# Will this change to a Trainium2 kernel pass its check?

The kernel runs 3 model parts in a row (eva02, sana, gemma270) on the 8 cores of one Trainium2 chip. It is written with Tile and Bass and kept as a source tree under src/, which a build step joins into one file. The check builds it, runs it in the instruction-level simulator with the race detector on, and compares the outputs with a reference. The source before the change passes.

## The change

~~~diff
--- a/src/sana/attend.py
+++ b/src/sana/attend.py
@@ -31,12 +31,10 @@
     for n in range(3):
         env.rows.open(c.ones, ar.bank(5 + n)[:, 0:CHUNK], "s_b_o", cols(n))
         nc.tensor.matmul(ar.bank(5 + n)[:, 0:CHUNK], c.ident, t["y"][:, cols(n)], start=False, stop=False)
-    spin(nc, s, ar, 4, c.ident, t["hT_s"][:].rearrange("p a b -> p (a b)")[:, 0:512], 8, [])
-def gather_states(env, s, t, free):
+    spin(nc, s, ar, 4, c.ident, t["hT_s"][:].rearrange("p a b -> p (a b)")[:, 0:512], 3, [])
+def gather_states(env, s, t):
     nc, ar, bd = env.nc, env.arena, t["bd"]
     ps = ar.bank(3)[:, 0:297].rearrange("p (j f) -> p j f", f=33)
-    for w in free:
-        s.pe.wait(*w)
     p = s.pe.sig(accumulate(nc, s, ar.bank(3)[:, 0:297], [(env.consts.ident, t["every"][:, r, :]) for r in range(8)]))
     got = []
     for q in range(4):
@@ -46,7 +44,7 @@
         for dst, src in ((bd[r, :, q * 32:q * 32 + 32], ps[r, :, 0:32]), (bd[r, :, 128 + q:129 + q], ps[r, :, 32:33])):
             n = lane.sig(nc.vector.tensor_copy(dst, src) if lane is s.dve else nc.scalar.copy(dst, src))
         got.append((lane, n))
-    spin(nc, s, ar, 4, env.consts.ident, t["hT_s"][:].rearrange("p a b -> p (a b)")[:, 0:512], 8, free)
+    spin(nc, s, ar, 4, env.consts.ident, t["hT_s"][:].rearrange("p a b -> p (a b)")[:, 0:512], 5, [])
     return got
 def mix(env, s, t, q, bd):
     nc, ar = env.nc, env.arena
--- a/src/sana/enter.py
+++ b/src/sana/enter.py
@@ -15,7 +15,7 @@
     norm.chunk(x[:, 0:128])
     norm.chunk(x[:, 512:1024], (s.dve, b))
     norm.finish()
-    spin(nc, s, ar, 7, env.consts.ident, t["hidT"][:, 0, 0:4, :].rearrange("p a b -> p (a b)"), 14, [])
+    spin(nc, s, ar, 7, env.consts.ident, t["hidT"][:, 0, 0:4, :].rearrange("p a b -> p (a b)"), 7, [])
     s.pe.wait(s.dve, b)
     for n in range(3):
         env.rows.open(env.consts.ones, ar.bank(n)[:, 0:CHUNK], "s_b_k", cols(n))
--- a/src/sana/layer.py
+++ b/src/sana/layer.py
@@ -1,19 +1,16 @@
 from src.common.ops import ADD
 from src.eva02 import hidden
 from src.gemma270 import cache, hand
-from src.common.warm import spin
 from src.sana import attend, enter, mlp
 from src.sana.config import CHUNK, cols
 def attention(env, s, t):
     q = attend.query(env, s, t)
     attend.open_residual(env, s, t)
-    free = cache.turn_keys(env, s, t, 2, [3, 4], lanes=(s.act, s.dve))
-    bd = attend.gather_states(env, s, t, free)
+    bd = attend.gather_states(env, s, t)
     env.stream.lift("states", s, s.pe, s.pe.n)
     mx = attend.mix(env, s, t, q, bd)
     norm = mlp.out_projection(env, s, t, mx)
-    free = cache.turn_keys(env, s, t, 3, [0, 1, 2])
-    mlp.second_norm(env, s, t, norm, free)
+    mlp.second_norm(env, s, t, norm)
     s.uses(*(t[n] for n in ("xh_s", "hT_s", "every", "qT", "bd", "mix_s", "mixT", "rden", "y")))
     s.uses(env.consts.half, env.vec_b.cols, env.rows.tile)
 def enter_section(env, t, ex, loads):
@@ -32,9 +29,9 @@
         nc.scalar.preload_act_table_set("gelu_apprx_tanh_and_others")
         up, down, x3 = [], [], mlp.keep_residual(env, s, t)
         own = mlp.up(env, s, t, 0, t["h2T_s"], up, (0, 1, 2), [], False)
-        spin(nc, s, env.arena, 4, env.consts.ident, t["h2T_s"][:, 0:4, :].rearrange("p a b -> p (a b)"), 3, [])
+        keys = [x for i in (2, 3) for x in cache.turn_keys(env, s, t, i, [6, 7], x3[1:], lanes=(s.dve,))]
         par = mlp.up(env, s, t, 1, t["h2T_s_par"], up, (3, 4, 5), [x3[2]], True)
-        done = mlp.down(env, s, t, 1, down, (6, 7, 0), par, False, [own[3]])
+        done = mlp.down(env, s, t, 1, down, (6, 7, 0), par, False, [own[3]] + keys)
         for n in range(3):
             lane = (s.dve, s.act, s.dve)[n]
             lane.wait(s.pe, done[n])
--- a/src/sana/mlp.py
+++ b/src/sana/mlp.py
@@ -17,11 +17,11 @@
     norm.finish()
     spin(nc, s, ar, 0, env.consts.ident, t["mixT"][:].rearrange("p a b -> p (a b)")[:, 0:512], 7, [])
     return norm
-def second_norm(env, s, t, norm, free):
+def second_norm(env, s, t, norm):
     nc, ar, xh, v = env.nc, env.arena, t["xh_s"], env.vec_b
     q = [norm.apply(xh[:, cols(n)], ar.bank(5 + n)[:, 0:CHUNK]) for n in range(3)]
     tiles = [(xh[:, k * 128:k * 128 + 128], q[k // 3], v("s_g_m", k), v("s_b_m", k), t["h2T_s"][:, k, :]) for k in range(9)]
-    got = Turner(nc, s, ar, env.consts.ident, tiles, [3, 4, 0, 1, 2], free, lanes=(s.act, s.dve)).all()
+    got = Turner(nc, s, ar, env.consts.ident, tiles, [3, 4, 0, 1, 2], lanes=(s.act, s.dve)).all()
     s.hold(*q[2], ar.pairs[2], ar.pairs[3])
     for i, bank in enumerate((3, 4, 0, 1, 2)):
         s.hold(*got[min(2 * i + 1, 8)], ar.pairs[bank // 2], t["h2T_s"])
--- a/src/schedule.py
+++ b/src/schedule.py
@@ -20,13 +20,12 @@
     st.add(gemma_loads.keys(g, 1))
     st.add(sana[:5])
     st.fence("stats")
-    st.add(sana[5:9])
+    st.add(sana[5:15])
+    st.fence("states")
+    st.add(sana[15:17])
     st.add(gemma_loads.keys(g, 2))
-    st.add(sana[9:12])
     st.add(gemma_loads.keys(g, 3))
-    st.add(sana[12:15])
-    st.fence("states")
-    st.add(sana[15:])
+    st.add(sana[17:])
     st.add(gemma_loads.weights(g))
 def run(env, outs):
     add_loads(env)
~~~

## Review

The diff moves cache.turn_keys from the attention stage into the MLP stage, with banks 6 and 7, waits x3[1:] and one lane. This asks where turn_keys is defined and where else it is called.

~~~text
$ grep -rnE 'turn_keys|keep_residual|gather_states|second_norm' src
src/sana/layer.py:10:    free = cache.turn_keys(env, s, t, 2, [3, 4], lanes=(s.act, s.dve))
src/sana/layer.py:11:    bd = attend.gather_states(env, s, t, free)
src/sana/layer.py:15:    free = cache.turn_keys(env, s, t, 3, [0, 1, 2])
src/sana/layer.py:16:    mlp.second_norm(env, s, t, norm, free)
src/sana/layer.py:33:        up, down, x3 = [], [], mlp.keep_residual(env, s, t)
src/sana/mlp.py:20:def second_norm(env, s, t, norm, free):
src/sana/mlp.py:28:def keep_residual(env, s, t):
src/sana/enter.py:78:    cache.turn_keys(env, s, t, 1, [4, 5], lanes=(s.act,))
src/sana/attend.py:35:def gather_states(env, s, t, free):
src/gemma270/cache.py:11:def turn_keys(env, s, t, i, banks, free=(), lanes=None):
src/eva02/layer.py:22:        s.hold_all(cache.turn_keys(env, s, t, 0, [2, 3], lanes=(s.act, s.dve)), env.arena.pairs[1])
src/eva02/mlp_in.py:31:def second_norm(env, s, t, norm):
src/eva02/mlp_in.py:44:    second_norm(env, s, t, out_projection(env, s, t))
~~~

The grep placed turn_keys at src/gemma270/cache.py:11, with calls for chunks 0 and 1 elsewhere and chunks 2 and 3 in src/sana/layer.py. This asks what it reads and writes, what it waits for, and what it returns.

~~~text
$ cat -n src/gemma270/cache.py | sed -n '1,60p'
1	from src.gemma270.loads import KEY_TILES
2	def load_values(env, s, t, lane, n):
3	    nc = env.nc
4	    nc.sync.wait_ge(lane.sem, n)
5	    for b in range(2):
6	        src = env.ins["gemma270_v_past"][b, 0].rearrange("(p t) e -> p t e", p=128)
7	        for a in range(0, 17, 6):
8	            tiles = slice(a, min(a + 6, 17))
9	            nc.sync.dma_start(out=t["V"][:, b, tiles], in_=src[:, tiles]).then_inc(env.sem("values"), 16)
10	    s.uses(t["V"])
11	def turn_keys(env, s, t, i, banks, free=(), lanes=None):
12	    nc, ar = env.nc, env.arena
13	    b, t0, t1 = KEY_TILES[i]
14	    load, w = env.stream.take(s)
15	    lanes, read, n = lanes or (s.act,), {}, 0
16	    for j in range(2):
17	        for a in range(t0, t1, 4):
18	            z, bank, lane = min(a + 4, t1), banks[n % len(banks)], lanes[n % len(lanes)]
19	            for x in read.get(bank, free):
20	                s.pe.wait(*x)
21	            for k in range(a, z):
22	                v = nc.tensor.transpose(ar.bank16(bank)[:, (k - a) * 128:(k - a) * 128 + 128], w[:, k - t0, j * 128:j * 128 + 128], env.consts.ident)
23	            p = s.pe.sig(v)
24	            lane.wait(s.pe, p)
25	            dst, src = t["KT"][:, b, j, a * 128:z * 128], ar.bank16(bank)[:, 0:(z - a) * 128]
26	            read[bank] = [(lane, lane.sig(nc.scalar.copy(dst, src) if lane is s.act else nc.vector.tensor_copy(dst, src)))]
27	            n += 1
28	    env.stream.give(s, load, p)
29	    s.uses(t["KT"])
30	    return [x for r in read.values() for x in r]
~~~

Lines 14 and 28 of src/gemma270/cache.py take a load from env.stream and give it back, so the load order in src/schedule.py matters; line 18 to 20 apply free to the first use of each bank. This asks where the stream's take, give, fence and lift are defined and called.

~~~text
$ grep -rnE 'def (take|give|fence|lift|add|issue|pump|keys|weights|loads)\b|stream\.(take|lift|fence|give)|KEY_TILES|class .*Stream' src
src/sana/layer.py:12:    env.stream.lift("states", s, s.pe, s.pe.n)
src/sana/layer.py:53:            env.stream.give(s, n, done[2])
src/sana/mlp.py:10:    loads = [env.stream.take(s) for _ in range(3)]
src/sana/mlp.py:16:        env.stream.give(s, n, p)
src/sana/mlp.py:40:            loads.append(env.stream.take(s))
src/sana/mlp.py:48:            env.stream.give(s, loads[k // 2][0], n)
src/sana/mlp.py:65:            loads.append(env.stream.take(s))
src/sana/enter.py:38:            load, w = env.stream.take(s)
src/sana/enter.py:45:            env.stream.give(s, load, done[-1] if u == 2 else s.pe.sig(v))
src/sana/loads.py:4:def loads(g):
src/sana/attend.py:8:    loads = [env.stream.take(s) for _ in range(3)]
src/sana/attend.py:26:        env.stream.give(s, n, p)
src/common/stream.py:5:class Stream:
src/common/stream.py:13:    def add(self, loads):
src/common/stream.py:15:    def fence(self, name):
src/common/stream.py:17:    def lift(self, name, s, lane, count):
src/common/stream.py:32:    def pump(self, s, upto=None, after=None):
src/common/stream.py:54:    def take(self, s):
src/common/stream.py:60:    def give(self, s, n, count):
src/gemma270/mlp.py:22:    load, w = env.stream.take(s)
src/gemma270/mlp.py:30:    env.stream.give(s, load, done[1])
src/gemma270/mlp.py:39:    load, w = env.stream.take(s)
src/gemma270/mlp.py:44:    env.stream.give(s, load, p)
src/gemma270/project.py:18:    (a, wa), (b, wb), (c, wkv) = (env.stream.take(s) for _ in range(3))
src/gemma270/project.py:29:        env.stream.give(s, n, p_v)
src/gemma270/leave.py:8:    (a, wa), (b, wb) = env.stream.take(s), env.stream.take(s)
src/gemma270/leave.py:14:    env.stream.give(s, a, p)
src/gemma270/leave.py:15:    env.stream.give(s, b, p)
src/gemma270/cache.py:1:from src.gemma270.loads import KEY_TILES
src/gemma270/cache.py:13:    b, t0, t1 = KEY_TILES[i]
src/gemma270/cache.py:14:    load, w = env.stream.take(s)
src/gemma270/cache.py:28:    env.stream.give(s, load, p)
src/gemma270/loads.py:2:KEY_TILES = ((0, 0, 9), (0, 9, 17), (1, 0, 9), (1, 9, 17))
src/gemma270/loads.py:3:def keys(g, i):
src/gemma270/loads.py:4:    b, t0, t1 = KEY_TILES[i]
src/gemma270/loads.py:6:def weights(g):
src/eva02/gate.py:16:            loads[j] = [env.stream.take(s) for _ in range(2)]
src/eva02/gate.py:25:                env.stream.give(s, loads[j][i][0], done[i])
src/eva02/attention.py:19:    env.stream.lift("start", s, s.pe, pr.last)
src/eva02/loads.py:3:def loads(g):
(48 lines in all)
~~~

The definitions lie in src/common/stream.py, lines 5 to 60, and sana's own takers in src/sana/mlp.py, attend.py and enter.py. This asks how take, give, lift and pump order the loads, which slots a load overwrites, and what a take of a fenced load does.

~~~text
$ cat -n src/common/stream.py | sed -n '1,75p'
1	from src.common.arena import BF16, SLOTS, SLOT
2	class Load:
3	    def __init__(self, shape, parts):
4	        self.shape, self.parts = shape, parts
5	class Stream:
6	    def __init__(self, tc, arena):
7	        self.nc, self.arena = tc.nc, arena
8	        self.filled = [tc.alloc_semaphore(f"filled{i}") for i in range(SLOTS)]
9	        self.level = [0] * SLOTS
10	        self.slots = [arena.place(f"slot{i}", [128, SLOT // 2], BF16, "ring", i * SLOT) for i in range(SLOTS)]
11	        self.fences = {}
12	        self.loads, self.issued, self.taken, self.credit, self.target = [], 0, 0, {}, {}
13	    def add(self, loads):
14	        self.loads += loads
15	    def fence(self, name):
16	        self.fences[name] = len(self.loads)
17	    def lift(self, name, s, lane, count):
18	        del self.fences[name]
19	        self.pump(s, after=(lane, count))
20	    def slot(self, n):
21	        return self.slots[n % SLOTS]
22	    def view(self, n):
23	        shape = self.loads[n].shape
24	        size = 1
25	        for d in shape:
26	            size *= d
27	        flat = self.slot(n)[:, 0:size]
28	        if len(shape) == 1:
29	            return flat
30	        names = " ".join("abc"[:len(shape)])
31	        return flat.rearrange(f"p ({names}) -> p {names}", **dict(zip("abc", shape)))
32	    def pump(self, s, upto=None, after=None):
33	        if after:
34	            self.nc.sync.wait_ge(after[0].sem, after[1])
35	        while self.issued < min([upto or len(self.loads), len(self.loads), *self.fences.values()]):
36	            n = self.issued
37	            if n >= SLOTS:
38	                if n - SLOTS not in self.credit:
39	                    return
40	                lane, count = self.credit[n - SLOTS]
41	                if lane is not None:
42	                    self.nc.sync.wait_ge(lane.sem, count)
43	            view = self.view(n)
44	            for pick, src in self.loads[n].parts:
45	                self.nc.sync.dma_start(out=pick(view), in_=src).then_inc(self.filled[n % SLOTS], 16)
46	                self.level[n % SLOTS] += 16
47	            self.target[n] = self.level[n % SLOTS]
48	            s.hold(s.pe, max(s.pe.n, 1), self.slot(n))
49	            self.issued += 1
50	    def peek(self, n):
51	        return self.view(n)
52	    def landed(self, n):
53	        return self.filled[n % SLOTS], self.target[n]
54	    def take(self, s):
55	        n = self.taken
56	        self.taken += 1
57	        s.pe.wait_dma(self.filled[n % SLOTS], self.target[n])
58	        s.late.append((self.slot(n), lambda: n in self.credit))
59	        return n, self.view(n)
60	    def give(self, s, n, count):
61	        self.credit[n] = (s.pe, count)
62	        s.hold(s.pe, count, self.slot(n))
63	        self.pump(s)
64	    def settle(self):
65	        self.credit = {n: (None, 0) for n in self.credit}
66	def by_rows(src, k0, k1, pick=lambda v: v, cols=None, step=1):
67	    src = src[:, :] if cols is None else src[:, cols]
68	    out = []
69	    for k in range(k0, k1, step):
70	        n = min(step, k1 - k)
71	        part = src[k * 128:(k + n) * 128, :].rearrange("(k p) c -> p k c", k=n)
72	        out.append((lambda v, a=k - k0, b=k - k0 + n: pick(v)[:, a:b], part))
73	    return out
~~~

The grep for the stream's calls placed the takers of src/sana/mlp.py at lines 10, 40 and 65, and the first grep placed keep_residual at line 28. This asks which takes surround the moved key turns, what x3 holds, and what banks 6 and 7 carry.

~~~text
$ cat -n src/sana/mlp.py | sed -n '1,80p'
1	from src.common.linear import accumulate
2	from src.common.norm import RowNorm
3	from src.common.ops import ADD, FN
4	from src.common.turn import Turner
5	from src.common.warm import spin
6	from src.sana.config import CHUNK, EPS, HIDDEN_TILES, cols, width
7	def out_projection(env, s, t, mx):
8	    nc, ar = env.nc, env.arena
9	    norm = RowNorm(env, s, "s_m", EPS)
10	    loads = [env.stream.take(s) for _ in range(3)]
11	    for n in range(3):
12	        pairs = [(t["mixT"][:, k, :], loads[k // 3][1][:, k % 3, cols(n)]) for k in range(9)]
13	        p = s.pe.sig(accumulate(nc, s, ar.bank(5 + n)[:, 0:CHUNK], pairs, True, mx))
14	        norm.chunk(ar.bank(5 + n)[:, 0:CHUNK], (s.pe, p))
15	    for n, _ in loads:
16	        env.stream.give(s, n, p)
17	    norm.finish()
18	    spin(nc, s, ar, 0, env.consts.ident, t["mixT"][:].rearrange("p a b -> p (a b)")[:, 0:512], 7, [])
19	    return norm
20	def second_norm(env, s, t, norm, free):
21	    nc, ar, xh, v = env.nc, env.arena, t["xh_s"], env.vec_b
22	    q = [norm.apply(xh[:, cols(n)], ar.bank(5 + n)[:, 0:CHUNK]) for n in range(3)]
23	    tiles = [(xh[:, k * 128:k * 128 + 128], q[k // 3], v("s_g_m", k), v("s_b_m", k), t["h2T_s"][:, k, :]) for k in range(9)]
24	    got = Turner(nc, s, ar, env.consts.ident, tiles, [3, 4, 0, 1, 2], free, lanes=(s.act, s.dve)).all()
25	    s.hold(*q[2], ar.pairs[2], ar.pairs[3])
26	    for i, bank in enumerate((3, 4, 0, 1, 2)):
27	        s.hold(*got[min(2 * i + 1, 8)], ar.pairs[bank // 2], t["h2T_s"])
28	def keep_residual(env, s, t):
29	    out = []
30	    for n in range(3):
31	        out.append((s.act, s.act.sig(env.nc.scalar.copy(t["x3"][:, cols(n)], env.arena.bank(5 + n)[:, 0:CHUNK]))))
32	    s.hold(*out[2], t["x3"])
33	    return out
34	def up(env, s, t, tile, src, loads, banks, free, give):
35	    nc, ar, v, got = env.nc, env.arena, env.vec_b, []
36	    for w in free:
37	        s.pe.wait(*w)
38	    for k in range(9):
39	        if k % 2 == 0 and len(loads) < 5:
40	            loads.append(env.stream.take(s))
41	        w = loads[k // 2][1][:, k % 2]
42	        for m in list(range(8)) + ([11, 8, 9, 10] if k == 8 else [8, 9, 10, 11]):
43	            p = width(m)
44	            ps = ar.bank(banks[m // 4])[0:p, m % 4 * 128:m % 4 * 128 + 128]
45	            x = nc.tensor.matmul(ps, w[:, m * 128:m * 128 + p], src[:, k, :], start=k == 0 and m % 4 == 0, stop=k == 8 and m in (3, 7, 10))
46	        n = s.pe.sig(x)
47	        if give and (k % 2 or k == 8):
48	            env.stream.give(s, loads[k // 2][0], n)
49	    s.act.wait(s.pe, n)
50	    for m in range(HIDDEN_TILES):
51	        p = width(m)
52	        ps = ar.bank(banks[m // 4])[0:p, m % 4 * 128:m % 4 * 128 + 128]
53	        a = s.act.sig(nc.scalar.activation(out=t["hidT_s"][0:p, tile, m, :], in_=ps, func=FN.Gelu_apprx_tanh, bias=v("s_b_mup", m)[0:p], scale=1.0))
54	        got.append((s.act, a))
55	    return got
56	def down(env, s, t, tile, loads, banks, hid, bias, free):
57	    nc, ar, done = env.nc, env.arena, {}
58	    for w in free:
59	        s.pe.wait(*w)
60	    for n in range(3):
61	        if bias:
62	            env.rows.open(env.consts.ones, ar.bank(banks[n])[:, 0:CHUNK], "s_b_mdown", cols(n))
63	    for k in range(HIDDEN_TILES):
64	        if k % 3 == 0 and len(loads) < 4:
65	            loads.append(env.stream.take(s))
66	        if hid:
67	            s.pe.wait(*hid[k])
68	        p = width(k)
69	        for n in range(3):
70	            x = nc.tensor.matmul(ar.bank(banks[n])[:, 0:CHUNK], t["hidT_s"][0:p, tile, k, :], loads[k // 3][1][0:p, k % 3, cols(n)], start=not bias and k == 0, stop=k == 11)
71	            if k == 11:
72	                done[n] = s.pe.sig(x)
73	    return done
~~~

A take needs its load issued (stream.py line 57), a load needs the credit of load n minus SLOTS (lines 37 to 42), and own up keeps five loads until par up gives them (mlp.py lines 39 to 48). This asks for SLOTS and SLOT.

~~~text
$ grep -rnE 'SLOTS|SLOT\b|"ring"|"(KT|x3|every|hT_s|hidT_s|h2T_s|h2T_s_par|xh_s|mixT|hidT|bd|V)", *\[|fence\(|\.lift\(|pump\(' src
src/sana/layer.py:12:    env.stream.lift("states", s, s.pe, s.pe.n)
src/schedule.py:16:    st.fence("start")
src/schedule.py:22:    st.fence("stats")
src/schedule.py:28:    st.fence("states")
src/common/arena.py:3:SLOT, SLOTS = 7168, 14
src/common/arena.py:4:SIZES = {"consts": 6656, "rows": 5120, "cache": 34816, "land": 19520, "work": 46272, "ring": SLOTS * SLOT}
src/common/stream.py:1:from src.common.arena import BF16, SLOTS, SLOT
src/common/stream.py:8:        self.filled = [tc.alloc_semaphore(f"filled{i}") for i in range(SLOTS)]
src/common/stream.py:9:        self.level = [0] * SLOTS
src/common/stream.py:10:        self.slots = [arena.place(f"slot{i}", [128, SLOT // 2], BF16, "ring", i * SLOT) for i in range(SLOTS)]
src/common/stream.py:15:    def fence(self, name):
src/common/stream.py:19:        self.pump(s, after=(lane, count))
src/common/stream.py:21:        return self.slots[n % SLOTS]
src/common/stream.py:32:    def pump(self, s, upto=None, after=None):
src/common/stream.py:37:            if n >= SLOTS:
src/common/stream.py:38:                if n - SLOTS not in self.credit:
src/common/stream.py:40:                lane, count = self.credit[n - SLOTS]
src/common/stream.py:45:                self.nc.sync.dma_start(out=pick(view), in_=src).then_inc(self.filled[n % SLOTS], 16)
src/common/stream.py:46:                self.level[n % SLOTS] += 16
src/common/stream.py:47:            self.target[n] = self.level[n % SLOTS]
src/common/stream.py:53:        return self.filled[n % SLOTS], self.target[n]
src/common/stream.py:57:        s.pe.wait_dma(self.filled[n % SLOTS], self.target[n])
src/common/stream.py:63:        self.pump(s)
src/eva02/attention.py:19:    env.stream.lift("start", s, s.pe, pr.last)
src/eva02/hidden.py:46:                env.stream.lift("stats", s, s.pe, s.pe.n)
src/eva02/own_norm.py:15:    env.stream.pump(s, 1)
~~~

The stream hands out loads strictly in order of addition (stream.py lines 35 and 55), so src/schedule.py fixes which load each take gets. This asks for the complete order of additions and the order in which the stages run.

~~~text
$ cat -n src/schedule.py | sed -n '1,70p'
1	from src.common import exchange
2	from src.common.outputs import Gathered
3	from src.eva02 import layer as eva02_layer
4	from src.eva02 import loads as eva02_loads
5	from src.eva02 import plan as eva02_plan
6	from src.gemma270 import layer as gemma_layer
7	from src.gemma270 import loads as gemma_loads
8	from src.gemma270 import plan as gemma_plan
9	from src.sana import layer as sana_layer
10	from src.sana import loads as sana_loads
11	from src.sana import plan as sana_plan
12	def add_loads(env):
13	    e, s, g = (lambda n: env.ins["eva02_" + n]), (lambda n: env.ins["sana_" + n]), (lambda n: env.ins["gemma270_" + n])
14	    eva, sana, st = eva02_loads.loads(e), sana_loads.loads(s), env.stream
15	    st.add(eva[:1])
16	    st.fence("start")
17	    st.add(eva[1:10])
18	    st.add(gemma_loads.keys(g, 0))
19	    st.add(eva[10:])
20	    st.add(gemma_loads.keys(g, 1))
21	    st.add(sana[:5])
22	    st.fence("stats")
23	    st.add(sana[5:9])
24	    st.add(gemma_loads.keys(g, 2))
25	    st.add(sana[9:12])
26	    st.add(gemma_loads.keys(g, 3))
27	    st.add(sana[12:15])
28	    st.fence("states")
29	    st.add(sana[15:])
30	    st.add(gemma_loads.weights(g))
31	def run(env, outs):
32	    add_loads(env)
33	    t = env.arena.place_all(eva02_plan.PLAN | sana_plan.PLAN | gemma_plan.plan())
34	    y0, y1 = (Gathered(env, f"y{i}", t[n], w, outs[i]) for i, (n, w) in enumerate((("y", 1024), ("y1", 1152))))
35	    with exchange.opened(env.tc, t, [y0.rows, y1.rows]) as cc:
36	        ex = exchange.Exchange(env.tc, cc)
37	        sana_layer.enter_section(env, t, ex, eva02_layer.run(env, t, ex))
38	        y0.send(ex)
39	        sana_layer.attention_section(env, t, ex)
40	        y0.store(ex)
41	        sana_layer.mlp_sections(env, t, ex)
42	        y1.send(ex)
43	        y1.store(ex)
44	        gemma_layer.attention_section(env, t, ex)
45	        gemma_layer.mlp_sections(env, t, ex, outs[2])
~~~

SLOTS is 14, and the new additions keep the take order. Open hazards: turn 3 may overwrite bank 6 or 7 before turn 2's last DVE copy, since cache.py line 15 starts a fresh read dict in each call and lines 19 to 20 then wait on free, here x3[1:]; banks 3 and 0 to 2 lost waits; sync may block. Where are wait, sig, hold, uses and bank16 defined?

~~~text
$ grep -rnE 'def (wait|wait_dma|sig|hold|hold_all|uses|bank|bank16|spin|settle)\b|class |late\b|self\.pairs' src/common
src/common/rowbias.py:2:class RowBias:
src/common/rowbias.py:12:    def wait(self, s):
src/common/turn.py:2:class Turner:
src/common/norm.py:5:class RowNorm:
src/common/warm.py:1:def spin(nc, s, arena, bank, lhsT, rhs, n, ready):
src/common/outputs.py:2:class Gathered:
src/common/arena.py:9:class Arena:
src/common/arena.py:13:        self.pairs = [ctx.enter_context(nc.psum_tensor(f"pair{i}", [128, 1024], F32)) for i in range(4)]
src/common/arena.py:23:    def bank(self, i):
src/common/arena.py:24:        return self.pairs[i // 2][:, i % 2 * 512:i % 2 * 512 + 512]
src/common/arena.py:25:    def bank16(self, i):
src/common/stream.py:2:class Load:
src/common/stream.py:5:class Stream:
src/common/stream.py:58:        s.late.append((self.slot(n), lambda: n in self.credit))
src/common/stream.py:64:    def settle(self):
src/common/lanes.py:2:class Lane:
src/common/lanes.py:5:    def sig(self, inst):
src/common/lanes.py:9:    def wait(self, other, n):
src/common/lanes.py:13:    def wait_dma(self, sem, n):
src/common/lanes.py:15:class Section:
src/common/lanes.py:20:        self.done, self.all, self.late, self.norm_read = {}, [], [], {}
src/common/lanes.py:21:    def hold(self, lane, n, *tensors):
src/common/lanes.py:23:    def hold_all(self, waits, *tensors):
src/common/lanes.py:26:    def uses(self, *tensors):
src/common/lanes.py:29:        for tensor, given in self.late:
src/common/lanes.py:36:class Lanes:
src/common/consts.py:10:class Consts:
src/common/vectors.py:2:class Vectors:
src/common/env.py:8:class Env:
src/common/linear.py:1:def accumulate(nc, s, out, pairs, opened=False, ready=()):
src/common/exchange.py:6:class Exchange:
~~~

The grep placed Lane.wait, Lane.sig and Section.hold in src/common/lanes.py, and the banks in arena.py, where lines 23 and 24 give bank i one half of a pair. This asks whether any of these adds a wait between a DVE copy and a later PE write, beyond explicit lane waits.

~~~text
$ cat -n src/common/lanes.py | sed -n '1,60p'
1	from contextlib import contextmanager
2	class Lane:
3	    def __init__(self, eng, sem):
4	        self.eng, self.sem, self.n, self.seen = eng, sem, 0, {}
5	    def sig(self, inst):
6	        inst.then_inc(self.sem, 1)
7	        self.n += 1
8	        return self.n
9	    def wait(self, other, n):
10	        if n > self.seen.get(id(other), 0):
11	            self.seen[id(other)] = n
12	            self.eng.wait_ge(other.sem, n)
13	    def wait_dma(self, sem, n):
14	        self.eng.wait_ge(sem, n)
15	class Section:
16	    def __init__(self, nc, sems):
17	        self.pe, self.act, self.dve, self.pool = (
18	            Lane(e, s) for e, s in zip((nc.tensor, nc.scalar, nc.vector, nc.gpsimd), sems)
19	        )
20	        self.done, self.all, self.late, self.norm_read = {}, [], [], {}
21	    def hold(self, lane, n, *tensors):
22	        self.done.setdefault((lane.sem, n), []).extend(t[:] for t in tensors)
23	    def hold_all(self, waits, *tensors):
24	        for w in waits:
25	            self.hold(*w, *tensors)
26	    def uses(self, *tensors):
27	        self.all.extend(tensors)
28	    def close(self):
29	        for tensor, given in self.late:
30	            if not given():
31	                self.hold(self.pe, self.pe.n, tensor)
32	        lanes = [x for x in (self.pe, self.act, self.dve, self.pool) if x.n]
33	        for x in lanes:
34	            self.hold(x, x.n, *self.all)
35	        return self.done
36	class Lanes:
37	    def __init__(self, tc):
38	        self.tc = tc
39	        self.sets = [[tc.alloc_semaphore(f"{e}{i}") for e in ("pe", "act", "dve", "pool")] for i in range(2)]
40	        self.turn = 0
41	    @contextmanager
42	    def section(self, name):
43	        s = Section(self.tc.nc, self.sets[self.turn])
44	        self.turn ^= 1
45	        done = {}
46	        with self.tc.tile_critical(name=name, done=done):
47	            yield s
48	            done.update(s.close())
~~~

The diff drops the wait on free before the bank 3 sum in attend.gather_states, and second_norm drops it for banks 3, 4, 0, 1, 2. This asks who last read banks 0 to 4 in src/sana/attend.py, and which PE waits there cover them.

~~~text
$ cat -n src/sana/attend.py | sed -n '1,75p'
1	from src.common.linear import accumulate
2	from src.common.ops import ADD, FN, MAX, MULT
3	from src.common.turn import Turner
4	from src.common.warm import spin
5	from src.sana.config import CHUNK, DEN_EPS, TILES, cols
6	def query(env, s, t):
7	    nc, ar, v = env.nc, env.arena, env.vec_b
8	    loads = [env.stream.take(s) for _ in range(3)]
9	    got = []
10	    for m in range(9):
11	        ps = ar.bank(m // 4)[:, m % 4 * 128:m % 4 * 128 + 128]
12	        w = accumulate(nc, s, ps, [(loads[k // 3][1][:, k % 3, m * 128:m * 128 + 128], t["hT_s"][:, k, :]) for k in range(TILES)])
13	        if m % 4 < 3 and m < 8:
14	            continue
15	        p = s.pe.sig(w)
16	        lane = (s.act, s.dve)[m // 4 % 2]
17	        lane.wait(s.pe, p)
18	        for i in range(m // 4 * 4, m + 1):
19	            src = ar.bank(m // 4)[:, i % 4 * 128:i % 4 * 128 + 128]
20	            if lane is s.act:
21	                x = nc.scalar.activation(out=t["qT"][:, i, :], in_=src, func=FN.Relu, bias=v("s_b_q", i), scale=1.0)
22	            else:
23	                x = nc.vector.tensor_scalar(out=t["qT"][:, i, :], in0=src, scalar1=v("s_b_q", i), scalar2=0.0, op0=ADD, op1=MAX)
24	            got.append((lane, lane.sig(x)))
25	    for n, _ in loads:
26	        env.stream.give(s, n, p)
27	    return got
28	def open_residual(env, s, t):
29	    nc, ar, c = env.nc, env.arena, env.consts
30	    env.rows.wait(s)
31	    for n in range(3):
32	        env.rows.open(c.ones, ar.bank(5 + n)[:, 0:CHUNK], "s_b_o", cols(n))
33	        nc.tensor.matmul(ar.bank(5 + n)[:, 0:CHUNK], c.ident, t["y"][:, cols(n)], start=False, stop=False)
34	    spin(nc, s, ar, 4, c.ident, t["hT_s"][:].rearrange("p a b -> p (a b)")[:, 0:512], 8, [])
35	def gather_states(env, s, t, free):
36	    nc, ar, bd = env.nc, env.arena, t["bd"]
37	    ps = ar.bank(3)[:, 0:297].rearrange("p (j f) -> p j f", f=33)
38	    for w in free:
39	        s.pe.wait(*w)
40	    p = s.pe.sig(accumulate(nc, s, ar.bank(3)[:, 0:297], [(env.consts.ident, t["every"][:, r, :]) for r in range(8)]))
41	    got = []
42	    for q in range(4):
43	        lane = (s.dve, s.act)[q // 2]
44	        lane.wait(s.pe, p)
45	        r = slice(q * 32, q * 32 + 32)
46	        for dst, src in ((bd[r, :, q * 32:q * 32 + 32], ps[r, :, 0:32]), (bd[r, :, 128 + q:129 + q], ps[r, :, 32:33])):
47	            n = lane.sig(nc.vector.tensor_copy(dst, src) if lane is s.dve else nc.scalar.copy(dst, src))
48	        got.append((lane, n))
49	    spin(nc, s, ar, 4, env.consts.ident, t["hT_s"][:].rearrange("p a b -> p (a b)")[:, 0:512], 8, free)
50	    return got
51	def mix(env, s, t, q, bd):
52	    nc, ar = env.nc, env.arena
53	    for w in bd:
54	        s.pe.wait(*w)
55	    ready = []
56	    for b in range(3):
57	        ps = ar.bank(b)[:, 0:396].rearrange("p (j f) -> p j f", f=132)
58	        for w in (q[3], q[7], q[8])[b:b + 1]:
59	            s.pe.wait(*w)
60	        for j in range(3):
61	            s.pe.wait(*q[3 * b + j])
62	            v = nc.tensor.matmul(ps[:, j], t["qT"][:, 3 * b + j, :], t["bd"][:, 3 * b + j, :], start=True, stop=True)
63	        p = s.pe.sig(v)
64	        s.dve.wait(s.pe, p)
65	        rd = t["rden"][:, b].rearrange("p (j h) -> p j h", h=4)
66	        n = s.dve.sig(nc.vector.tensor_scalar(out=rd, in0=ps[:, :, 128:132], scalar1=DEN_EPS, scalar2=None, op0=ADD))
67	        s.dve.wait(s.dve, n)
68	        n = s.dve.sig(nc.vector.reciprocal(out=rd, in_=rd))
69	        s.dve.wait(s.dve, n)
70	        out = t["mix_s"][:, cols(b)].rearrange("p (j h e) -> p j h e", j=3, h=4)
71	        src = ps[:, :, 0:128].rearrange("p j (h e) -> p j h e", h=4)
72	        ready.append((s.dve, s.dve.sig(nc.vector.tensor_tensor(out=out, in0=src, in1=rd.unsqueeze(3).to_broadcast([128, 3, 4, 32]), op=MULT))))
73	    tiles = [(t["mix_s"][:, k * 128:k * 128 + 128], ready[k // 3], None, None, t["mixT"][:, k, :]) for k in range(9)]
74	    return Turner(nc, s, ar, env.consts.ident, tiles, [3, 4], bd, lanes=(s.act, s.dve)).all()
~~~

The diff puts both key turns between own up and par up in src/sana/layer.py. This asks what the whole of mlp_sections orders around them.

~~~text
$ cat -n src/sana/layer.py | sed -n '1,70p'
1	from src.common.ops import ADD
2	from src.eva02 import hidden
3	from src.gemma270 import cache, hand
4	from src.common.warm import spin
5	from src.sana import attend, enter, mlp
6	from src.sana.config import CHUNK, cols
7	def attention(env, s, t):
8	    q = attend.query(env, s, t)
9	    attend.open_residual(env, s, t)
10	    free = cache.turn_keys(env, s, t, 2, [3, 4], lanes=(s.act, s.dve))
11	    bd = attend.gather_states(env, s, t, free)
12	    env.stream.lift("states", s, s.pe, s.pe.n)
13	    mx = attend.mix(env, s, t, q, bd)
14	    norm = mlp.out_projection(env, s, t, mx)
15	    free = cache.turn_keys(env, s, t, 3, [0, 1, 2])
16	    mlp.second_norm(env, s, t, norm, free)
17	    s.uses(*(t[n] for n in ("xh_s", "hT_s", "every", "qT", "bd", "mix_s", "mixT", "rden", "y")))
18	    s.uses(env.consts.half, env.vec_b.cols, env.rows.tile)
19	def enter_section(env, t, ex, loads):
20	    with env.lanes.section("s_enter") as s:
21	        enter.run(env, s, t, hidden.down_own(env, s, t, loads))
22	    ex.gather("states", t["every"][:], t["state"][:], block=True)
23	    env.stream.settle()
24	def attention_section(env, t, ex):
25	    with env.lanes.section("s_attention") as s:
26	        attention(env, s, t)
27	    ex.to_partner("h2_s", t["h2T_s_par"][:], t["h2T_s"][:])
28	    env.stream.settle()
29	def mlp_sections(env, t, ex):
30	    section, nc = env.lanes.section, env.nc
31	    with section("s_up") as s:
32	        nc.scalar.preload_act_table_set("gelu_apprx_tanh_and_others")
33	        up, down, x3 = [], [], mlp.keep_residual(env, s, t)
34	        own = mlp.up(env, s, t, 0, t["h2T_s"], up, (0, 1, 2), [], False)
35	        spin(nc, s, env.arena, 4, env.consts.ident, t["h2T_s"][:, 0:4, :].rearrange("p a b -> p (a b)"), 3, [])
36	        par = mlp.up(env, s, t, 1, t["h2T_s_par"], up, (3, 4, 5), [x3[2]], True)
37	        done = mlp.down(env, s, t, 1, down, (6, 7, 0), par, False, [own[3]])
38	        for n in range(3):
39	            lane = (s.dve, s.act, s.dve)[n]
40	            lane.wait(s.pe, done[n])
41	            src = env.arena.bank((6, 7, 0)[n])[:, 0:CHUNK]
42	            v = lane.sig(nc.scalar.copy(t["part_s"][:, cols(n)], src) if lane is s.act else nc.vector.tensor_copy(t["part_s"][:, cols(n)], src))
43	            s.hold(lane, v, t["part_s"], env.arena.pairs[3], env.arena.pairs[0])
44	        nc.scalar.preload_act_table_set("abs_reciprocal_sqrt_and_small")
45	        s.hold(*own[11], env.arena.pairs[1])
46	        s.hold(*par[11], env.arena.pairs[1], env.arena.pairs[2], t["hidT_s"])
47	        s.uses(t["h2T_s"], t["h2T_s_par"], env.vec_b.cols, env.consts.half)
48	    ex.to_partner("part_s", t["part_s_in"][:], t["part_s"][:])
49	    env.stream.settle()
50	    with section("s_down") as s:
51	        done = mlp.down(env, s, t, 0, down, (2, 3, 4), None, True, [])
52	        for n, _ in down:
53	            env.stream.give(s, n, done[2])
54	        x = s.dve.sig(nc.vector.tensor_tensor(out=t["x3"][:], in0=t["x3"][:], in1=t["part_s_in"][:], op=ADD))
55	        y = []
56	        s.dve.wait(s.dve, x)
57	        for n in range(3):
58	            s.dve.wait(s.pe, done[n])
59	            y.append((s.dve, s.dve.sig(nc.vector.tensor_tensor(out=t["y1"][:, cols(n)], in0=t["x3"][:, cols(n)], in1=env.arena.bank(2 + n)[:, 0:CHUNK], op=ADD))))
60	        s.hold(*y[2], t["y1"])
61	        hand.turn_last_rows(env, s, t, y[0:2], 6, [])
62	        s.uses(t["x3"], t["part_s_in"], t["hidT_s"], env.rows.tile, env.consts.half, *env.arena.pairs[1:4])
63	    ex.swap("tokens", t["x_in"][:], t["hand"][:].rearrange("p s k b -> p s (k b)"), block=True)
64	    env.stream.settle()
~~~

lanes.py lines 9 to 12 emit explicit waits, and layer.py lines 33 to 37 put none on DVE between the two turns. Turn 3 with x3[1:] waits on ACT counts (mlp.py line 31), so turn 2's last reads of banks 6 and 7 stay open. This asks how the detector treats PSUM accesses of different engines.

~~~text
$ grep -rnE '[Rr]ace ?(detect|condition|check)|detect_race|happens.before|vector.clock' lib/concourse
(library or docs, not printed)
~~~

The grep showed that the parameter detect_race_conditions defaults to True at lib/concourse/bass.py line 1412; its lines did not show how PSUM accesses of different engines are judged. No wait that was read orders turn 3's first PE writes after turn 2's last DVE copies. This asks whether the check reports that race.

## Verdict

1. The change moves key turns 2 and 3 into s_up, back to back on banks 6 and 7, with DVE copies and free x3[1:].
2. Before, turn 2 used banks 3 and 4, and turn 3 used banks 0, 1, 2, with gather_states and second_norm waiting on the returned copies.
3. Load order: schedule.py now adds sana[15:17], keys 2, keys 3, then sana[17:], matching up, turns, down. stream.py holds 14 slots; own up keeps five loads. A block on sync is unlikely, though sana/loads.py was not read.
4. Lost waits: bank 3 in gather_states and banks 0 to 4 in second_norm have no key turn before them in that section; mix waits on q and bd, and out_projection receives mx. The Turner code was not read, so these are likely closed.
5. keep_residual's reads of banks 6 and 7 are covered by x3[1:]; down waits on own[3] and keys.
6. Weighing most: cache.py line 15 starts an empty read dict per call. KEY_TILES[2] gives three groups for each of two j, so groups 0 to 5. PE waits for group 3's copy before group 5, but not for groups 4 (bank 6) and 5 (bank 7) before turn 3's first transposes. Turn 3 then waits on its DMA and ACT counts already seen, and transposes into bank 6, and next bank 7, while DVE may still read. Lane.wait is explicit and adds nothing. The keys given to down come too late. The result is likely a data race on PSUM.

Forecast: data race.

## The check

~~~text
tile_stack_eva02_sana_gemma270.py: 47 modules, 1813 lines
E   concourse.bass_interp.WorkerRaceCondition: Worker process crashed during simulation: 1 (exit code 1), 2 (exit code 1), 3 (exit code 1), 4 (exit code 1), 5 (exit code 1), 6 (exit code 1), 7 (exit code 1), 8 (exit code 1)
E   Worker 1 raised bass_rust.PsumBankConflict: PSUM bank conflict (core 0): DVE READ(pair3) and the earlier PE WRITE(pair3) both use PSUM bank 6, partitions 0-31, and nothing orders them: the earlier instruction is PE instruction #1171 and engine DVE is only synchronized with PE instructions through #1167. Two engines may not access one 2048-byte PSUM bank within the same 32-partition quadrant at the same time, reads included and whether or not their bytes overlap (here partitions 0-127 on PE and 0-127 on DVE): the bank is one single-ported RAM per partition and the hardware does not arbitrate. On trn2 the NEFF runs to completion and NRT reports TRAINIUM_NC_ERROR_TYPE_PSUM_COLLISION (NRT_EXEC_COMPLETED_WITH_ERR, code 1004), a colliding read can return corrupted data and a colliding Activation or DVE write is mostly dropped; measured for every pairing of a PE write, an Activation read or write and a DVE read or write in one block, clean across quadrants and across banks. Order the two with a semaphore wait, or put them on different banks. (neuron-cc's scheduler fences such pairs, in 
E   Prior Instruction I-7187 :  PE Matmult out=[dt.bfloat16@pair3_set+256:[[2048, 128], [1, 128]]] in=[dt.bfloat16@timed_kernel/tables_b_109_set:[[384, 128], [1, 128]], dt.bfloat16@timed_kernel/slot6_100_set+512:[[3584, 128], [1, 128]]] start_tensor_calc=True stop_tensor_calc=True is_transpose=True tile_size=(128, 128) tile_position=(0, 0)  layer=timed_kernel
E   Current Instruction I-7179 : DVE TensorCopy wait:S[pe1]>=117 out=[dt.bfloat16@timed_kernel/KT_201_set+7040:[[8704, 128], [1, 512]]] in=[dt.bfloat16@pair3_set:[[2048, 128], [1, 512]]]  update:S[dve1]++1 layer=timed_kernel
E   Prior WRITE AP: PhysicalAccessPattern(ap=[[2048, 128], [1, 128]], offset=256, dtype=dt.bfloat16, dynamic_ap_info=None, memref='pair3', memsetref='pair3_set', shape_register=None, bass_ap=None)
E   Current READ AP: PhysicalAccessPattern(ap=[[2048, 128], [1, 512]], offset=0, dtype=dt.bfloat16, dynamic_ap_info=None, memref='pair3', memsetref='pair3_set', shape_register=None, bass_ap=None)
E   Prior Instruction Traceback:
E     File "test_sim_stack_eva02_sana_gemma270.py", line 1161, in test_tile_stack_eva02_sana_gemma270
E       _rtest()
E     File "test_sim_stack_eva02_sana_gemma270.py", line 867, in test_tile_stack_eva02_sana_gemma270
E       _ret = tile_stack_eva02_sana_gemma270_kernel(tc, ins, outs)
E     File "src/main.py:17, in tile_stack_eva02_sana_gemma270_kernel
E       schedule__run(common_env__Env(tc, common_arena__Arena(tc.nc, ctx), ins), outs)
E     File "src/schedule.py:40, in schedule__run
E       sana_layer__mlp_sections(env, t, ex)
E     File "src/sana/layer.py:32, in sana_layer__mlp_sections
E       keys = [x for i in (2, 3) for x in gemma270_cache__turn_keys(env, s, t, i, [6, 7], x3[1:], lanes=(s.dve,))]
E     File "src/gemma270/cache.py:22, in gemma270_cache__turn_keys
E       v = nc.tensor.transpose(ar.bank16(bank)[:, (k - a) * 128:(k - a) * 128 + 128], w[:, k - t0, j * 128:j * 128 + 128], env.consts.ident)
E   Current Instruction Traceback:
E     File "test_sim_stack_eva02_sana_gemma270.py", line 1161, in test_tile_stack_eva02_sana_gemma270
E       _rtest()
E     File "test_sim_stack_eva02_sana_gemma270.py", line 867, in test_tile_stack_eva02_sana_gemma270
E       _ret = tile_stack_eva02_sana_gemma270_kernel(tc, ins, outs)
E     File "src/main.py:17, in tile_stack_eva02_sana_gemma270_kernel
E       schedule__run(common_env__Env(tc, common_arena__Arena(tc.nc, ctx), ins), outs)
E     File "src/schedule.py:40, in schedule__run
E       sana_layer__mlp_sections(env, t, ex)
E     File "src/sana/layer.py:32, in sana_layer__mlp_sections
E       keys = [x for i in (2, 3) for x in gemma270_cache__turn_keys(env, s, t, i, [6, 7], x3[1:], lanes=(s.dve,))]
E     File "src/gemma270/cache.py:26, in gemma270_cache__turn_keys
E       read[bank] = [(lane, lane.sig(nc.scalar.copy(dst, src) if lane is s.act else nc.vector.tensor_copy(dst, src)))]
E   (The other workers' errors are in this exception's `raised`, and on stderr.)
1 failed
~~~

## Finding the cause

The message named a DVE read of pair3, bank 6, with no order against a PE write by the second key turn, reported as a PSUM bank conflict. The patch hands the first turn's returned copies to the second turn as its free list. This asks whether the check then passes.

The check names PSUM bank 6 (pair3): the PE transpose of src/gemma270/cache.py line 22 and the DVE copy of line 26 are unordered, DVE being synchronized with PE only through instruction #1167 while the write is #1171. Each turn_keys call starts an empty read dict (line 15), so the first use of a bank waits on free alone. Line 32 of src/sana/layer.py gives both turns x3[1:], which are ACT counts. Turn 2 ends with group 4 in bank 6 and group 5 in bank 7; PE waited for group 3's copy at most. Turn 3 then writes elements from offset 256 of bank 6 while the copy of 512 columns may still read. The comprehension collects the copies for down, too late for turn 3.

~~~diff
--- a/src/sana/layer.py
+++ b/src/sana/layer.py
@@ -29,7 +29,8 @@
         nc.scalar.preload_act_table_set("gelu_apprx_tanh_and_others")
         up, down, x3 = [], [], mlp.keep_residual(env, s, t)
         own = mlp.up(env, s, t, 0, t["h2T_s"], up, (0, 1, 2), [], False)
-        keys = [x for i in (2, 3) for x in cache.turn_keys(env, s, t, i, [6, 7], x3[1:], lanes=(s.dve,))]
+        keys = cache.turn_keys(env, s, t, 2, [6, 7], x3[1:], lanes=(s.dve,))
+        keys = cache.turn_keys(env, s, t, 3, [6, 7], keys, lanes=(s.dve,))
         par = mlp.up(env, s, t, 1, t["h2T_s_par"], up, (3, 4, 5), [x3[2]], True)
         done = mlp.down(env, s, t, 1, down, (6, 7, 0), par, False, [own[3]] + keys)
         for n in range(3):
~~~

Likely the check passes: turn 3 waits for the DVE copies of groups 4 and 5 before its first write to banks 6 and 7, and down still waits for turn 3's last copies of both banks. The load order, the banks and the shortened spins stay as the change set them.

~~~text
tile_stack_eva02_sana_gemma270.py: 47 modules, 1814 lines
Relative error of output 0 in the simulator: 4.780e-03
Relative error of output 1 in the simulator: 4.270e-03
Relative error of output 2 in the simulator: 5.732e-03
1 passed
~~~

## Why

The changed line in src/sana/layer.py ran key turns 2 and 3 back to back on banks 6 and 7, with x3[1:], which are ACT counts, as free for both. In src/gemma270/cache.py, turn_keys starts an empty read dict per call, so turn 3's first transpose into each bank had no wait on turn 2's last DVE copy from it. The check reported a PsumBankConflict on pair3, bank 6, between a PE transpose and a DVE copy into KT. The patch passed turn 2's returned copies to turn 3 as free and kept the banks; that run passed.

In these runs, turn 3 failed on turn 2's banks with free naming only older ACT copies; it held there with turn 2's returned copies in free, and before the change on banks other than turn 2's.

Read before the verdict: src/gemma270/cache.py:1-60, src/common/stream.py:1-75, src/sana/mlp.py:1-80, src/schedule.py:1-70, src/common/lanes.py:1-60, src/sana/attend.py:1-75, src/sana/layer.py:1-70.
